# Will this change to a Trainium2 kernel pass its check?

The kernel runs 3 model parts in a row (ditl, santa, persimmon) on the 8 cores of one Trainium2 chip. It is written with Tile and Bass and kept as a source tree under src/, which a build step joins into one file. The check builds it, runs it in the instruction-level simulator with the race detector on, and compares the outputs with a reference. The source before the change passes.

## The change

~~~diff
--- a/src/ditl/layer.py
+++ b/src/ditl/layer.py
@@ -37,7 +37,6 @@
         env.stream.hold()
         weights.k(env, (1,))
         weights.v(env)
-        weights.mod(env, 1)
         mod.columns(env, m, 0, 1)
         ln.scale_first(env, m, turned)
         consts.build_sums(env)
@@ -52,9 +51,8 @@
                     exchange.scatter(cc, 2, dst[rows, h], own[rows], "R p S t -> S p R t", wait=last, acquire=dst[:])
         qkv.values(env, m)
         exchange.scatter(cc, 3, m.v[:, :, :, 0:64], m.vo[:].rearrange("p s (h f) -> p s h f", h=2), "R p S h f -> S p R h f", acquire=m.v[:])
-        mod.compute(env, m, 1, 1)
-        exchange.gather(cc, 4, m.z1[:], m.part1[:], "R i f -> S R (i f)")
         env.stream.hold()
+        weights.mod(env, 1)
         weights.out(env)
         weights.up(env, range(0, 8))
         mod.load_gates(env, m)
@@ -62,10 +60,11 @@
         attention.run(env, m)
         for g, mix in enumerate((m.mix0, m.mix1)):
             exchange.scatter(cc, 5, m.mixes[:, :, g, :], mix[:], "R p (S i) -> S p R i", wait=g == 1, acquire=m.mixes[:])
-        warm.up(env, 6, 7)
+        mod.compute(env, m, 1, 1)
+        exchange.gather(cc, 4, m.z1[:], m.part1[:], "R i f -> S R (i f)")
+        warm.up(env, 14, 7)
         mod.columns(env, m, 1, 1)
         mod.gate(env, m, 0, 0)
-        warm.up(env, 4, 7)
 def feed_forward_half(env, load_next):
     m = env.ditl
     out.run(env, m)
--- a/src/ditl/weights.py
+++ b/src/ditl/weights.py
@@ -1,7 +1,7 @@
 from src.common.weights import tiled
 def mod(env, part):
     cols = (slice(0, 2048), slice(2048, 6144))[part]
-    env.stream.load(f"a_mod{part}", [128, cols.stop - cols.start], lambda t: [(t[:], env.ins["ditl_w_mod"][:, cols])], slot=part)
+    env.stream.load(f"a_mod{part}", [128, cols.stop - cols.start], lambda t: [(t[:], env.ins["ditl_w_mod"][:, cols])], slot=6 * part)
 def rows(env, name, slots, js=None):
     for j in js if js is not None else range(len(slots)):
         env.stream.load(f"a_{name}{j}", [128, 4, 1024], lambda t, j=j: [(t[:], tiled(env.ins[f"ditl_w_{name}"], 4 * j, 4))], slot=slots[j])
~~~

## Review

The change moves weights.mod for part 1 behind a later hold, gives it slot 6, and moves mod.compute and the gather on channel 4 behind the scatters on channel 5. Which files does src/ hold?

~~~text
$ wc -l src/*
    1 src/NAME
  206 src/build.py
   28 src/common/arena.py
    6 src/common/bias.py
   15 src/common/columns.py
   52 src/common/consts.py
    9 src/common/env.py
   17 src/common/exchange.py
   18 src/common/groups.py
   24 src/common/norm.py
   26 src/common/section.py
   37 src/common/stream.py
   17 src/common/tokens.py
   14 src/common/types.py
    8 src/common/warm.py
    8 src/common/weights.py
   58 src/ditl/attention.py
    6 src/ditl/config.py
   41 src/ditl/ffn.py
   87 src/ditl/layer.py
   38 src/ditl/ln.py
   56 src/ditl/mod.py
   36 src/ditl/out.py
   70 src/ditl/pipeline.py
   42 src/ditl/plan.py
   49 src/ditl/qkv.py
   21 src/ditl/weights.py
   23 src/main.py
    6 src/persimmon/config.py
   19 src/persimmon/keys.py
   41 src/persimmon/layer.py
   22 src/persimmon/ln.py
   18 src/persimmon/out.py
   40 src/persimmon/plan.py
   25 src/persimmon/prepare.py
   21 src/persimmon/proj.py
   51 src/persimmon/rotate.py
   22 src/persimmon/scores.py
   25 src/persimmon/softmax.py
   48 src/persimmon/values.py
   13 src/persimmon/weights.py
   68 src/santa/attention.py
    6 src/santa/config.py
   61 src/santa/ffn.py
   39 src/santa/fold.py
  130 src/santa/layer.py
   37 src/santa/ln.py
   39 src/santa/out.py
   45 src/santa/plan.py
   54 src/santa/qkv.py
   14 src/santa/weights.py
   10 src/schedule.py
 1867 total
~~~

The list shows src/ditl/layer.py with 87 lines, and src/common/stream.py and src/common/exchange.py beside it. In which order does src/ditl/layer.py put loads, scatters and gathers around the moved lines?

~~~text
$ cat -n src/ditl/layer.py | sed -n '1,80p'
1	from src.common import columns, consts, exchange, tokens, warm
2	from src.common.types import ACT, ALL
3	from src.ditl import attention, ffn, ln, mod, out, plan, qkv, weights
4	from src.santa import weights as santa_weights
5	def start(env):
6	    nc, m = env.nc, env.ditl
7	    nc.scalar.preload_act_table(ACT.Tanh)
8	    weights.mod(env, 0)
9	    mod.load(env, m)
10	    for i, (p, n, rows) in enumerate(tokens.own_rows(env.ins["ditl_x"], env.pid)):
11	        (nc.sync, nc.scalar)[i % 2].dma_start(out=m.x[p : p + n, :], in_=rows)
12	    weights.q(env)
13	    weights.k(env, (0,))
14	def vectors(env):
15	    pack = columns.Pack(env.ditl.rows)
16	    for name in ("b_mod", "b_q", "b_k", "b_up"):
17	        pack.load(env.nc.gpsimd, name, env.ins["ditl_" + name])
18	    qkv.load(env, env.ditl)
19	    return pack
20	def attention_half(env):
21	    nc, tc = env.nc, env.tc
22	    m = env.ditl = env.arena.table("a", plan.TABLE)
23	    nc.vector.memset(m.v[:], 1.0)
24	    landing = [m.z0[:], m.z1[:], m.q[0:64, 0], m.q[64:128, 1], m.k[0:64, 0], m.k[64:128, 1], m.v[:, :, :, 0:64], m.mixes[:]]
25	    with tc.collective(replica_groups=ALL, shared_outs=landing, sems=6) as cc:
26	        start(env)
27	        c = consts.build(env)
28	        pack = vectors(env)
29	        mod.silu(env, m)
30	        mod.compute(env, m, 0, 1)
31	        exchange.gather(cc, 0, m.z0[:], m.part0[:], "R i f -> S R (i f)")
32	        turned = ln.first(env, m)
33	        consts.build_rest(env)
34	        pack.turn(nc, env.arena.bank(7), c.ident)
35	        pack.out(nc, m.bmod[:], "b_mod", "b_up")
36	        qkv.prepare(env, m)
37	        env.stream.hold()
38	        weights.k(env, (1,))
39	        weights.v(env)
40	        weights.mod(env, 1)
41	        mod.columns(env, m, 0, 1)
42	        ln.scale_first(env, m, turned)
43	        consts.build_sums(env)
44	        warm.up(env, 5, 7)
45	        for i, (name, own, dst) in enumerate((("q", m.qo, m.q), ("k", m.ko, m.k))):
46	            qkv.turned(env, m, name, own, 48 + 8 * i, i)
47	            for h in range(2):
48	                rows, last = slice(64 * h, 64 * h + 64), h == 1
49	                if i == 0:
50	                    exchange.scatter(cc, 1, dst[rows, h], own[rows].rearrange("p s (g i) -> p s g i", g=2), "R p S g i -> S p g R i", wait=last, acquire=dst[:])
51	                else:
52	                    exchange.scatter(cc, 2, dst[rows, h], own[rows], "R p S t -> S p R t", wait=last, acquire=dst[:])
53	        qkv.values(env, m)
54	        exchange.scatter(cc, 3, m.v[:, :, :, 0:64], m.vo[:].rearrange("p s (h f) -> p s h f", h=2), "R p S h f -> S p R h f", acquire=m.v[:])
55	        mod.compute(env, m, 1, 1)
56	        exchange.gather(cc, 4, m.z1[:], m.part1[:], "R i f -> S R (i f)")
57	        env.stream.hold()
58	        weights.out(env)
59	        weights.up(env, range(0, 8))
60	        mod.load_gates(env, m)
61	        warm.up(env, 8, 7)
62	        attention.run(env, m)
63	        for g, mix in enumerate((m.mix0, m.mix1)):
64	            exchange.scatter(cc, 5, m.mixes[:, :, g, :], mix[:], "R p (S i) -> S p R i", wait=g == 1, acquire=m.mixes[:])
65	        warm.up(env, 6, 7)
66	        mod.columns(env, m, 1, 1)
67	        mod.gate(env, m, 0, 0)
68	        warm.up(env, 4, 7)
69	def feed_forward_half(env, load_next):
70	    m = env.ditl
71	    out.run(env, m)
72	    mod.gate(env, m, 1, 0)
73	    warm.up(env, 5, 7)
74	    out.norm_second(env, m)
75	    env.stream.hold()
76	    santa_weights.projections(env)
77	    weights.down(env, range(0, 2))
78	    load_next(env)
79	    ffn.up(env, m)
80	    weights.down(env, range(2, 8))
~~~

The list shows src/common/stream.py with 37 lines. How does its load place a tile in a slot, and what do hold and a slot number do?

~~~text
$ cat -n src/common/stream.py | sed -n '1,37p'
1	from src.common.types import BF16, KB
2	SLOT = 8 * KB
3	SLOTS = 12
4	RING = 104 * KB
5	CACHE = 80 * KB
6	class Stream:
7	    def __init__(self, env):
8	        self.env, self.loads = env, {}
9	        self.sems = [env.tc.alloc_semaphore(f"slot{i}") for i in range(SLOTS + 3)]
10	        self.gate, self.held, self.opened, self.passed = env.tc.alloc_semaphore("gate"), 0, 0, 0
11	        self.paused = env.tc.alloc_semaphore("paused")
12	    def hold(self):
13	        self.held += 1
14	    def pause(self):
15	        self.held += 1
16	        self.passed = self.held
17	        with self.env.tc.tile_critical(name="pause", done={(self.paused, 1): []}):
18	            self.env.nc.sync.wait_ge(self.gate, self.held)
19	            self.env.nc.sync.nop().then_inc(self.paused, 1)
20	    def go(self, engine):
21	        self.opened += 1
22	        engine.nop().then_inc(self.gate, 1)
23	    def load(self, name, shape, srcs, slot):
24	        at = RING + slot * SLOT if slot < SLOTS else CACHE + (slot - SLOTS) * SLOT
25	        t = self.env.arena.place(f"w_{name}", shape, BF16, at)
26	        parts, done, sem = srcs(t), {}, self.sems[slot]
27	        with self.env.tc.tile_critical(name=f"load_{name}", done=done):
28	            if self.passed < self.held:
29	                self.passed = self.held
30	                self.env.nc.sync.wait_ge(self.gate, self.held)
31	            for view, src in parts:
32	                self.env.nc.sync.dma_start(out=view, in_=src).then_inc(sem, 16)
33	            done[(sem, 16 * len(parts))] = [t[:]]
34	        self.loads[name] = t
35	        return t
36	    def get(self, name):
37	        return self.loads[name]
~~~

The list shows src/ditl/weights.py with 21 lines. Which slots do the weights of this layer take?

~~~text
$ cat -n src/ditl/weights.py | sed -n '1,21p'
1	from src.common.weights import tiled
2	def mod(env, part):
3	    cols = (slice(0, 2048), slice(2048, 6144))[part]
4	    env.stream.load(f"a_mod{part}", [128, cols.stop - cols.start], lambda t: [(t[:], env.ins["ditl_w_mod"][:, cols])], slot=part)
5	def rows(env, name, slots, js=None):
6	    for j in js if js is not None else range(len(slots)):
7	        env.stream.load(f"a_{name}{j}", [128, 4, 1024], lambda t, j=j: [(t[:], tiled(env.ins[f"ditl_w_{name}"], 4 * j, 4))], slot=slots[j])
8	def q(env, js=None):
9	    rows(env, "q", (2, 3), js)
10	def k(env, js=None):
11	    rows(env, "k", (4, 5), js)
12	def v(env):
13	    rows(env, "v", (6, 7))
14	def out(env):
15	    rows(env, "o", (8, 9))
16	def up(env, js):
17	    for j in js:
18	        part = (512 * j, 512 * j + 512)
19	        env.stream.load(f"a_up{j}", [128, 8, 512], lambda t, part=part: [(t[:], tiled(env.ins["ditl_w_up"], 0, 8, part))], slot=(10, 11, 0, 1, 2, 3, 4, 5)[j])
20	def down(env, js):
21	    rows(env, "down", (6, 7, 10, 11, 0, 1, 2, 3), js)
~~~

The list shows src/common/exchange.py with 17 lines. What do scatter and gather wait on, and what does their channel number select?

~~~text
$ cat -n src/common/exchange.py | sed -n '1,17p'
1	from src.common.types import ADD
2	class Due:
3	    total = {}
4	def _land(cc, slot, inc, wait, acquire, sources=()):
5	    key = (id(cc), slot)
6	    Due.total[key] = Due.total.get(key, 0) + inc
7	    if wait:
8	        cc.wait_inc(cc.sems[slot], Due.total.pop(key), acquire=[acquire], acquire_for_writing=list(sources))
9	def gather(cc, slot, dst, src, pattern, wait=True, acquire=None):
10	    inc = cc.remote_dma_broadcast_einops(dst, src, remote_sem=cc.sems[slot], repeat=pattern)
11	    _land(cc, slot, inc, wait, dst if acquire is None else acquire)
12	def scatter(cc, slot, dst, src, pattern, wait=True, acquire=None, **sizes):
13	    inc = cc.remote_dma_broadcast_einops(dst, src, remote_sem=cc.sems[slot], rearrange=pattern, sizes=sizes or None)
14	    _land(cc, slot, inc, wait, dst if acquire is None else acquire)
15	def reduce(cc, slot, dst, src, pattern, **sizes):
16	    inc = cc.remote_dma_broadcast_einops(dst, src, remote_sem=cc.sems[slot], reduce=pattern, op=ADD, sizes=sizes or None)
17	    _land(cc, slot, inc, True, dst, [src])
~~~

The list shows src/ditl/mod.py with 56 lines. Which tiles, PSUM banks and engines do compute, columns, gate and load_gates use?

~~~text
$ cat -n src/ditl/mod.py | sed -n '1,56p'
1	from src.common.section import section
2	from src.common.types import ACT, ADD, MUL
3	from src.ditl import config as cfg
4	TILES = (16, 32)
5	def load(env, m):
6	    env.nc.scalar.dma_start(out=m.cond[:], in_=env.ins["ditl_cond"][:, :])
7	def load_gates(env, m):
8	    for g, first in enumerate((cfg.GATE1, cfg.GATE2)):
9	        env.nc.sync.dma_start(out=m.bgate[:, g, :], in_=env.ins["ditl_b_mod"][first : first + 1024].unsqueeze(0))
10	def silu(env, m):
11	    nc, c, ps = env.nc, env.consts, env.arena.bank(1)[:, 0:1]
12	    nc.scalar.activation(m.th[:], m.cond[:], ACT.Tanh, scale=0.5)
13	    nc.vector.tensor_scalar(out=m.th[:], in0=m.th[:], scalar1=1.0, scalar2=0.5, op0=ADD, op1=MUL)
14	    nc.vector.tensor_tensor(out=m.srow[:], in0=m.th[:], in1=m.cond[:], op=MUL)
15	    nc.tensor.matmul(ps, m.srow[:], c.ones[0:1, 0:1], start=True, stop=True)
16	    nc.vector.tensor_copy(m.sc[:], ps)
17	def compute(env, m, part, which):
18	    nc, c, n, w = env.nc, env.consts, TILES[part], env.stream.get(f"a_mod{part}")
19	    ps, t, rows = env.arena.bank(0), env.arena.bank(1), (m.part0, m.part1)[part]
20	    with section(env, f"a_mod{part}", which) as s:
21	        for i in range(n):
22	            last = nc.tensor.matmul(ps[:, i : i + 1], w[:, i * 128 : (i + 1) * 128], m.sc[:], start=True, stop=True)
23	        nc.vector.wait_ge(s.pe.sem, s.pe.up(last))
24	        nc.tensor.wait_ge(s.dve.sem, s.dve.up(nc.vector.tensor_copy(m.own[:, 0:n], ps[:, 0:n])))
25	        k = s.pe.up(nc.tensor.transpose(t[0:n, 0:128], m.own[:, 0:n], c.ident32[:]))
26	        nc.vector.wait_ge(s.pe.sem, k)
27	        s.dve.up(nc.vector.tensor_copy(rows[:], t[0:n, 0:128]))
28	        s.free(s.pe, w, m.sc, m.own, c.ident32, *env.arena.banks(0))
29	        s.free(s.dve, m.own, rows, *env.arena.banks(0))
30	def columns(env, m, part, which):
31	    nc, c, n, z = env.nc, env.consts, TILES[part], (m.z0, m.z1)[part]
32	    ps, first = env.arena.bank(0), 16 * part
33	    with section(env, f"a_columns{part}", which) as s:
34	        for i in range(n):
35	            last = nc.tensor.matmul(ps[:, i : i + 1], z[:, i * 128 : (i + 1) * 128], c.ones[0:8, 0:1], start=True, stop=True)
36	        if part == 0:
37	            env.stream.go(nc.tensor)
38	        nc.vector.wait_ge(s.pe.sem, s.pe.up(last))
39	        k = s.dve.up(nc.vector.tensor_tensor(out=m.cols[:, first : first + n], in0=ps[:, 0:n], in1=m.bmod[:, first : first + n], op=ADD))
40	        nc.vector.wait_ge(s.dve.sem, k)
41	        scale = m.cols[:, (cfg.C_SCALE1, cfg.C_SCALE2)[part] :][:, 0:8]
42	        s.dve.up(nc.vector.tensor_scalar_add(scale, scale, 1.0))
43	        s.free(s.pe, z, c.ones, *env.arena.banks(0))
44	        s.free(s.dve, m.cols, m.bmod, *env.arena.banks(0))
45	def gate(env, m, g, which):
46	    nc, c, a, first = env.nc, env.consts, env.arena, (cfg.GATE1, cfg.GATE2)[g] - 2048
47	    out = (m.gate0, m.gate1)[g]
48	    with section(env, f"a_gate{g}", which) as s:
49	        for half in range(2):
50	            bank, cols = a.bank(4 + half), slice(first + half * 512, first + half * 512 + 512)
51	            nc.tensor.matmul(bank, c.ones[0:8, :], m.z1[:, cols], start=True, stop=False)
52	            n = s.pe.up(nc.tensor.matmul(bank, c.ones[0:1, :], m.bgate[:, g, half * 512 : (half + 1) * 512], start=False, stop=True))
53	            nc.scalar.wait_ge(s.pe.sem, n)
54	            s.act.up(nc.scalar.copy(out[:, half * 512 : (half + 1) * 512], bank))
55	        s.free(s.pe, m.z1, m.bgate, c.ones, *a.banks(4, 5))
56	        s.free(s.act, out, *a.banks(4, 5))
~~~

stream.load puts slot 6 at RING + 6*SLOT, so slot 6 starts at 104+48=152 KB, the start that weights.py line 13 gives a_v0. Hazards named: a_v0 against a_mod1 in slot 6, the gate count, banks 0 and 1 against attention, the order of the gather on channel 4 and the scatters on channel 5. Which tiles and banks does the v product free?

~~~text
$ cat -n src/ditl/qkv.py | sed -n '1,49p'
1	from src.common import bias
2	from src.common.section import section
3	from src.common.types import ACT, ADD
4	def load(env, m):
5	    bias.load(env.nc.gpsimd, m.brow, [env.ins[name][:] for name in ("ditl_b_v", "ditl_b_o", "ditl_b_down")])
6	def prepare(env, m):
7	    nc = env.nc
8	    for h, lo in ((0, 64), (1, 0)):
9	        nc.vector.memset(m.q[lo : lo + 64, h], 0.0)
10	        nc.vector.memset(m.k[lo : lo + 64, h], 1.0)
11	    nc.vector.memset(m.mw[:], 0.0)
12	def turned(env, m, name, out, first, which):
13	    nc, a = env.nc, env.arena
14	    ws = [env.stream.get(f"a_{name}{j}") for j in range(2)]
15	    banks = (0, 1) if name == "q" else (4, 5)
16	    with section(env, f"a_{name}", which) as s:
17	        for half, b in enumerate(banks):
18	            ps = a.bank(b)
19	            for i in range(4):
20	                for k in range(8):
21	                    w = ws[k // 4][:, k % 4, (4 * half + i) * 128 : (4 * half + i + 1) * 128]
22	                    last = nc.tensor.matmul(ps[:, i * 128 : (i + 1) * 128], w, m.h[:, k, :], start=k == 0, stop=k == 7)
23	            n, pairs = s.pe.up(last), slice(4 * half, 4 * half + 4)
24	            col = m.bmod[:, first + 4 * half : first + 4 * half + 4]
25	            if half == 0:
26	                nc.vector.wait_ge(s.pe.sem, n)
27	                s.dve.up(nc.vector.tensor_tensor(out=out[:, pairs, :], in0=ps.rearrange("p (s t) -> p s t", s=4), in1=col.unsqueeze(2).broadcast_to([128, 4, 128]), op=ADD))
28	            else:
29	                nc.scalar.wait_ge(s.pe.sem, n)
30	                for i in range(4):
31	                    s.act.up(nc.scalar.activation(out[:, 4 + i, :], ps[:, i * 128 : (i + 1) * 128], ACT.Identity, bias=col[:, i : i + 1]))
32	        s.free(s.pe, m.h, *ws, *a.banks(*banks))
33	        s.free(s.dve, out, m.bmod, *a.banks(banks[0]))
34	        s.free(s.act, out, m.bmod, *a.banks(banks[1]))
35	def values(env, m):
36	    nc, a, c = env.nc, env.arena, env.consts
37	    ws = [env.stream.get(f"a_v{j}") for j in range(2)]
38	    with section(env, "a_v") as s:
39	        for half in range(2):
40	            ps, cols = a.bank(6 + half), slice(512 * half, 512 * half + 512)
41	            bias.start(nc, ps, c.ones, m.brow, 0, cols)
42	            for k in range(8):
43	                last = nc.tensor.matmul(ps, m.h[:, k, :], ws[k // 4][:, k % 4, cols], start=False, stop=k == 7)
44	            eng, up, copy = ((nc.vector, s.dve, nc.vector.tensor_copy), (nc.scalar, s.act, nc.scalar.copy))[half]
45	            eng.wait_ge(s.pe.sem, s.pe.up(last))
46	            up.up(copy(m.vo[:, 4 * half : 4 * half + 4, :].rearrange("p s f -> p (s f)"), ps))
47	        s.free(s.pe, m.h, m.brow, c.ones, *ws, *a.banks(6, 7))
48	        s.free(s.dve, m.vo, *a.banks(6))
49	        s.free(s.act, m.vo, *a.banks(7))
~~~

In src/ditl/weights.py, slots 0 and 1 return in up(2) and up(3), slot 6 in down(0). Which banks does attention hold, on which engines, and where does it open the gate?

~~~text
$ cat -n src/ditl/attention.py | sed -n '1,58p'
1	from src.ditl.pipeline import Pipeline, Unit
2	from src.common.section import section
3	from src.common.types import AX, BF16, MUL
4	from src.ditl import config as cfg
5	def unit(env, m, g, h):
6	    nc, c, index = env.nc, env.consts, 2 * g + h
7	    lo, free = 64 * h, 64 - 64 * h
8	    queries = m.q[:, h, g].rearrange("p r i -> p (r i)")
9	    keys = m.k[:, h].rearrange("p r t -> p (r t)")
10	    def score(i):
11	        def f(pair, b):
12	            q = queries[:, i * 128 : (i + 1) * 128]
13	            last = nc.tensor.matmul(pair[:, b, :], q, keys[:, b * 512 : (b + 1) * 512], start=True, stop=True)
14	            if index + i + b == 0:
15	                env.stream.go(nc.tensor)
16	            return last
17	        return f
18	    def maxima(i):
19	        return lambda pair: (pair.rearrange("p b f -> p (b f)"), m.mw[:, index, free + i : free + i + 1])
20	    def key(j):
21	        def f(bank):
22	            last = nc.tensor.matmul(bank, keys[:, j * 128 : (j + 1) * 128], queries, start=True, stop=True)
23	            return last, bank, m.pt[:, index % 2, j, :]
24	        return f
25	    def turn(t):
26	        return nc.tensor.transpose(t, m.mw[:, index, :], c.ident[:])
27	    def shift(t):
28	        out = queries[free : free + 64].rearrange("p (b f) -> p b f", b=4)
29	        src = t[free : free + 64].unsqueeze(1).broadcast_to([64, 4, 128])
30	        return nc.vector.tensor_tensor(out=out, in0=src, in1=c.blocks[free : free + 64], op=MUL)
31	    def weigh(j, bank):
32	        for i in range(4):
33	            last = nc.tensor.matmul(bank[:, 65 * i : 65 * i + 65], m.pt[:, index % 2, j, i * 128 : (i + 1) * 128], m.v[:, j, h, :],
34	                                    start=j == 0 and i == 0, stop=j == 7, skip_group_check=True)
35	        return last
36	    def norm(s, bank):
37	        out = bank[:, 0:260].rearrange("p (t f) -> p t f", t=4)
38	        rec = m.rec[:, index, :]
39	        n = s.dve.up(nc.vector.reciprocal(rec, out[:, :, 64]))
40	        nc.vector.wait_ge(s.dve.sem, n)
41	        s.dve.up(nc.vector.tensor_tensor(out=m.mixq[:, 4 * g : 4 * g + 4, lo : lo + 64], in0=out[:, :, 0:64],
42	                                         in1=rec.unsqueeze(2).broadcast_to([128, 4, 64]), op=MUL))
43	    def after(s, bank, n):
44	        t, mix = bank.bitcast(BF16)[:, 0:512], (m.mix0, m.mix1)[g]
45	        nc.tensor.wait_ge(s.dve.sem, n)
46	        for i in range(4):
47	            last = nc.tensor.transpose(t[:, i * 128 : (i + 1) * 128], m.mixq[:, 4 * g + i, :], c.ident[:])
48	        nc.scalar.wait_ge(s.pe.sem, s.pe.up(last))
49	        s.act.up(nc.scalar.copy(mix[:], t))
50	        s.free(s.act, mix)
51	    return Unit([score(i) for i in range(4)], [maxima(i) for i in range(4)], turn, shift, [key(j) for j in range(8)], weigh, norm, after if h else None)
52	def run(env, m):
53	    c = env.consts
54	    with section(env, "a_attention") as s:
55	        Pipeline(env, s, cfg.SCALE).run([unit(env, m, g, h) for g in range(2) for h in range(2)])
56	        s.free(s.pe, m.q, m.k, m.v, m.pt, m.mw, m.mixq, c.ident, *env.arena.banks(*range(8)))
57	        s.free(s.dve, m.q, m.mw, m.rec, m.mixq, c.blocks, *env.arena.banks(*range(8)))
58	        s.free(s.act, m.pt, *env.arena.banks(*range(8)))
~~~

mod.compute and mod.columns both use a section with s.free and counts. How does a section acquire and release, and which semaphores does the argument which select?

~~~text
$ cat -n src/common/section.py | sed -n '1,26p'
1	from contextlib import contextmanager
2	ENGINES = ("pe", "act", "dve", "pool", "sp")
3	class Count:
4	    def __init__(self, sem):
5	        self.sem, self.n = sem, 0
6	    def up(self, inst, by=1):
7	        inst.then_inc(self.sem, by)
8	        self.n += by
9	        return self.n
10	class Section:
11	    def __init__(self, sems, done):
12	        self.done = done
13	        for name, sem in zip(ENGINES, sems):
14	            setattr(self, name, Count(sem))
15	    def free(self, count, *tensors, at=None):
16	        self.done.setdefault((count.sem, count.n if at is None else at), []).extend(t[:] for t in tensors)
17	@contextmanager
18	def section(env, name, which=0):
19	    done = {}
20	    s = Section(env.sems[which], done)
21	    with env.tc.tile_critical(name=name, done=done):
22	        yield s
23	        for e in ENGINES:
24	            c = getattr(s, e)
25	            if c.n:
26	                done.setdefault((c.sem, c.n), [])
~~~

Attention uses section 0, frees banks 0 to 7, and its first score opens the gate (lines 14 to 15, 54 to 58). Sections count from zero on env.sems[which], so order between critical blocks matters. Where do docs explain tile_critical, its done argument and its ordering?

~~~text
$ grep -rnE 'tile_critical|wait_inc|shared_outs' docs
(library or docs, not printed)
~~~

The grep pointed to docs/trainium-docs/programming-models/02-tile.md lines 118 to 140 for tile_critical. What does a section with done wait for at its entry, and how may its semaphores be used again?

~~~text
$ cat -n docs/trainium-docs/programming-models/02-tile.md | sed -n '80,159p'
(library or docs, not printed)
~~~

The file list shows src/main.py with 23 lines, and Tile may issue out of traced order. What order does it set for the schedule?

~~~text
$ cat -n src/main.py | sed -n '1,23p'
1	from contextlib import ExitStack
2	from concourse import mybir
3	from src.common.arena import Arena
4	from src.common.env import Env
5	from src.common.stream import Stream
6	from src import schedule
7	EIGHT = ("core_a", "core_b", "hbm")
8	def input_shard_spec():
9	    return {
10	        "ditl_w_mod": (EIGHT, None), "ditl_cond": (None, EIGHT),
11	        "santa_w_q": (None, EIGHT), "santa_b_q": (EIGHT,),
12	        "santa_w_up": (None, EIGHT), "santa_b_up": (EIGHT,), "santa_w_down": (EIGHT, None),
13	        **{f"persimmon_w_{n}": (None, EIGHT) for n in "qkvo"}, **{f"persimmon_b_{n}": (EIGHT,) for n in "qkvo"},
14	        "persimmon_k_past": (None, EIGHT, None, None), "persimmon_v_past": (None, EIGHT, None, None),
15	    }
16	def tile_stack_ditl_santa_persimmon_kernel(tc, ins, outs):
17	    nc, engines = tc.nc, mybir.EngineType
18	    with ExitStack() as stack:
19	        env = Env(tc, ins, outs, Arena(nc, stack))
20	        stack.enter_context(tc.manual_schedule(engines={engines.PE, engines.DVE, engines.Pool, engines.SP}))
21	        env.pid = nc.partition_id([engines.SP, engines.Activation])
22	        env.stream = Stream(env)
23	        schedule.run(env)
~~~

main.py line 20 keeps traced order on PE, DVE, Pool and SP. In this layer slot 6 is taken by a_v0, a_mod1 and a_down0 in that order. The moved users stay in a traced order that Tile can guard. Does the check pass with them?

## Verdict

1. The change puts a_mod1 in slot 6, behind hold 2, and puts mod.compute and gather 4 behind attention.
2. Slot 6 begins at 104+6*8=152 KB, where a_v0 lies. qkv.values is traced earlier and frees a_v0 at its last PE count (qkv.py 47). Tile treats placements by alloc_sbuf_tensor_at on shared bytes under different names as aliases, so the DMA waits. a_down0 waits likewise for compute's free (mod.py 28). The count of slot6 is listed in done and counted from each entry.
3. Gate: the load waits for 2. mod.py 37 gives 1 and attention.py 15 gives 2 at the first score. Attention reads no streamed tile, and its sole wait-relevant inputs are traced earlier. compute, which needs the load, now follows it. No cycle.
4. Banks 0 and 1: attention frees all banks at its last PE, DVE and ACT counts (attention.py 56 to 58), so compute waits.
5. Pool keeps traced order: scatter 5 and its marker, then gather 4, each with its own slot. columns waits for z1.
6. Section set 1 goes a_k, mod1, columns; Tile adds entry counts. Not opened: the ring code behind the sends and env.py, weighed as low risk.

Forecast: passes.

## The check

~~~text
tile_stack_ditl_santa_persimmon.py: 50 modules, 1711 lines
Relative error of output 0 in the simulator: 2.339e-03
Relative error of output 1 in the simulator: 4.617e-03
Relative error of output 2 in the simulator: 4.890e-03
1 passed
~~~

## What the pass rests on

The check passed: the changed kernel gives relative errors of 2.339e-03, 4.617e-03 and 4.890e-03. The choice that matters most is that PE reaches the first score, and so go number 2, before compute waits for a_mod1. Does the kernel stop when compute stands ahead of attention again, with the load still behind hold 2?

The new load of a_mod1 is the first behind hold 2, so SP waits for gate 2 (stream.py line 30) before it starts the DMA. PE makes that increment inside attention, at the first score (attention.py line 15). The change is safe because mod.compute, which needs a_mod1, is traced after attention.run, and main.py line 20 keeps PE in traced order. With compute ahead of attention, PE should wait for a DMA that SP starts after an increment still queued behind PE's own wait, a cycle.

~~~diff
--- a/src/ditl/layer.py
+++ b/src/ditl/layer.py
@@ -57,10 +57,10 @@
         weights.up(env, range(0, 8))
         mod.load_gates(env, m)
         warm.up(env, 8, 7)
+        mod.compute(env, m, 1, 1)
         attention.run(env, m)
         for g, mix in enumerate((m.mix0, m.mix1)):
             exchange.scatter(cc, 5, m.mixes[:, :, g, :], mix[:], "R p (S i) -> S p R i", wait=g == 1, acquire=m.mixes[:])
-        mod.compute(env, m, 1, 1)
         exchange.gather(cc, 4, m.z1[:], m.part1[:], "R i f -> S R (i f)")
         warm.up(env, 14, 7)
         mod.columns(env, m, 1, 1)
~~~

Deadlock, likely in the run and not at the build: SP waits for the gate semaphore to reach 2, PE waits for semaphore slot6 to count the a_mod1 load, and the other engines stand behind them.

~~~text
tile_stack_ditl_santa_persimmon.py: 50 modules, 1711 lines
E   concourse.bass_interp.DeadlockException: Deadlock detected!
Core 3 deadlocked waiting for Sem126 (gate), sem=1 is_ge 2 in I-6810
Core 3 deadlocked waiting for Sem106 (pe1), sem=5 is_ge 6 in I-6825
Core 3 deadlocked waiting for Sem101 (pe0), sem=8 is_ge 15 in I-6855
Core 3 deadlocked waiting for Sem102 (act0), sem=9 is_ge 29 in I-6865
Core 3 deadlocked waiting for Sem117 (slot6), sem=16 is_ge 32 in I-607
(cores stuck: [0, 1, 2, 3, 4, 5, 6, 7]; every core's waits and its program are in check.log)
1 failed
~~~

## Why

In src/ditl/layer.py the load of a_mod1 now stands behind the second hold, so SP waits for semaphore gate to reach 2. PE makes that increment at attention's first score (src/ditl/attention.py line 15), and mod.compute, whose matmuls read a_mod1, is traced after attention.run. With compute traced ahead of attention, the run deadlocked: gate stood at 1 of 2, slot6 at 16 of 32. That bears out the order of compute and go. The runs do not isolate the reuse of slot 6 after a_v0, the PSUM banks, or the order of scatters 5 and gather 4. In the two orders that held, PE's go for the hold ahead of a_mod1's load was traced before the compute that reads it; in the order that failed, it was traced after.

Read before the verdict: src/ditl/layer.py:1-80, src/common/stream.py:1-37, src/ditl/weights.py:1-21, src/common/exchange.py:1-17, src/ditl/mod.py:1-56, src/ditl/qkv.py:1-49, src/ditl/attention.py:1-58, src/common/section.py:1-26, docs/trainium-docs/programming-models/02-tile.md:80-159, src/main.py:1-23.
